# Will this change to a Trainium2 kernel pass its check?

The kernel runs 3 model parts in a row (loftr, citri, dsdec) on the 8 cores of one Trainium2 chip. It is written with Tile and Bass and kept as a source tree under src/, which a build step joins into one file. The check builds it, runs it in the instruction-level simulator with the race detector on, and compares the outputs with a reference. The source before the change passes.

## The change

~~~diff
--- a/src/citri/down.py
+++ b/src/citri/down.py
@@ -10,8 +10,9 @@
     k.nc.gpsimd.memset(a.pat[:, 0:6], 1.0).then_inc(k.pool, 1)
     k.nc.gpsimd.memset(a.pat[:, 6:7], 128.0).then_inc(k.pool, 1)
     k.nc.gpsimd.memset(a.pat[:, 7:14], 0.0).then_inc(k.pool, 1)
-    k.nc.sync.dma_start(out=a.brow[0:1, 0:2, :].rearrange("o i c -> o (i c)"), in_=k.ins["citri_b_down0"].rearrange("(o c) -> o c", o=1)).then_inc(k.small.bdown, 16)
     return n._replace(pool=n.pool + 3)
+def bias(k):
+    k.nc.sync.dma_start(out=k.a.brow[0:1, 0:2, :].rearrange("o i c -> o (i c)"), in_=k.ins["citri_b_down0"].rearrange("(o c) -> o c", o=1)).then_inc(k.small.bdown, 16)
 def rows(k, n, act):
     nc, a = k.nc, k.a
     out = [a.f32(BANK)[:, o * W:o * W + W] for o in range(8)]
--- a/src/citri/norm.py
+++ b/src/citri/norm.py
@@ -1,7 +1,7 @@
 from src.citri import conv
 from src.citri.config import ORDER, VEC
 from src.common import consts, norms
-def run(k, n, pe):
+def run(k, n, pe, wait, filled):
     nc, a = k.nc, k.a
     for i, (engine, copy, sem) in enumerate(((nc.scalar, nc.scalar.copy, k.act), (nc.vector, nc.vector.tensor_copy, k.dve), (nc.scalar, nc.scalar.copy, k.act))):
         engine.wait_ge(k.pe, pe - 2 + i)
@@ -12,10 +12,12 @@
     nc.tensor.wait_ge(k.act, n.act)
     nc.tensor.wait_ge(k.dve, n.dve)
     n = norms.mean(k, n, a.ones10[:], 2, 128, [a.ub[:, b, :] for b in range(8)], a.mu2[:])
-    consts.warm(k, 6, 24)
+    n = wait(n)
+    consts.warm(k, 6, 6)
     spans = (slice(0, 3), slice(3, 6), slice(6, 8))
     n = norms.center(k, n, [(src, a.c2[:, b, c], a.mu2[:, c], m) for i in range(3) for src, b, c, m in conv.parts(a, i)],
                      [(a.c2[:, s, :], a.c2q[:, s, :], 2 * i + 2) for i, s in enumerate(spans)])
+    n = filled(n)
     n = norms.deviation(k, n, a.ones10[:], 3, 128, [(a.c2q[:, b, :], n.act - 2 + b // 3) for b in range(8)], a.eps[:, 1:2], a.rs3[:])
     consts.warm(k, 6, 18)
     return norms.scale(k, n, a.c2, a.rs3[:], a.h3, 128, a.vc2, [VEC["g_a"] + b for b in ORDER])
--- a/src/citri/plan.py
+++ b/src/citri/plan.py
@@ -3,6 +3,6 @@
     "ones10 vc2 diag wup wdown wsq wex vr3 vc3 csb cs turn ub mu2 c2 c2q rs3 gb2 hid2 pat wq3 rot lat2 lat3 lat4 lat5 latT2 qs qpad whose "
 )
 PAIR = (
-    "ident brow pat y0o gb2 h3p psend vc2 wdown wsq ysb wuk wukT wkv lat3 lat4 lat5 latT3 latT4 latT5 "
+    "ident brow pat y0o gb2 h3p psend vc2 wdown wsq ysb wuk wukT wkv lat5 latT5 "
 )
 
--- a/src/common/arena.py
+++ b/src/common/arena.py
@@ -36,7 +36,7 @@
     ("x3f", [128, 8, 48], F32), ("x3", [128, 8, 48], BF), ("x3q", [128, 8, 48], BF), ("xg", [128, 16, 48], BF), ("r3", [128, 48], F32), ("r3c", [48, 1], F32),
     ("qn", [128, 2, 48], BF), ("qr", [64, 2, 48], BF), ("qs", [128, 8, 10, 6], BF), ("qall", [128, 8, 10, 6], BF), ("qpad", [128, 5, 6, 32], BF),
     ("kvs", [48, 72], BF), ("kvall", [6, 8, 72], BF), ("latn", [6, 576], BF), ("lsq", [6, 4], F32), ("krt", [64, 6], BF),
-    ("newT", [128, 5, 6], BF), ("P", [96, 2, 512], BF), ("smx", [96, 2, 8], F32), ("dg", [96, 2, 96], BF), ("PT", [128, 2, 4, 96], BF), ("pn", [96, 2, 6], BF), ("PTn", [6, 2, 96], BF), ("ctxT", [128, 4, 96], BF),
+    ("newT", [128, 5, 6], BF), ("P", [96, 2, 512], BF), ("smx", [96, 2, 8], F32), ("sown", [96, 2, 3], F32), ("snew", [96, 2], F32), ("dg", [96, 2, 96], BF), ("PT", [128, 2, 4, 96], BF), ("pn", [96, 2, 6], BF), ("PTn", [6, 2, 96], BF), ("ctxT", [128, 4, 96], BF),
     ("y2T", [128, 16, 48], BF), *((f"y2r{q}", [48, 512], BF) for q in range(4)), ("rotT", [64, 6, 512], BF),
 ]
 PSEND = [("psend", [128, 8, 128], BF)]
--- a/src/common/softmax.py
+++ b/src/common/softmax.py
@@ -11,9 +11,8 @@
     nc.scalar.wait_ge(k.dve, dve)
     nc.scalar.activation(out=out, in_=src, func=AF.Exp, scale=scale, bias=stats[:, 1:2], accum_out=stats[:, 2:3]).then_inc(k.act, 1)
     return n._replace(act=n.act + 1)
-def late(k, n, src, stats, scale, pe, dve):
+def late(k, n, src, stats, scale, dve):
     nc = k.nc
-    nc.vector.wait_ge(k.pe, pe)
     nc.vector.wait_ge(k.dve, dve)
     nc.vector.tensor_scalar(stats[:, 3:4], src, stats[:, 0:1], -scale, OP.max, OP.mult).then_inc(k.dve, 1)
     nc.scalar.wait_ge(k.dve, n.dve + 1)
--- a/src/dsdec/cache.py
+++ b/src/dsdec/cache.py
@@ -17,13 +17,15 @@
             cols = [slice(128 * (2 * h + c), 128 * (2 * h + c) + 128) for c in range(2)]
             transposes.turn(k, pair[h], ((k.a.lat[first + i][:, j, cols[c]], c * 512 + j * 128) for c in range(2) for j in range(4))).then_inc(k.pe, 1)
     return n._replace(pe=n.pe + 2 * len(banks))
-def copied(k, n, first, banks, pe):
+def copied(k, n, first, banks, pe, alone=False):
     nc = k.nc
+    act, dve = (nc.scalar, nc.scalar.copy, k.act), (nc.vector, nc.vector.tensor_copy, k.dve)
     for i, (*pair, _, _) in enumerate(banks):
-        for h, (engine, copy, sem) in enumerate(((nc.scalar, nc.scalar.copy, k.act), (nc.vector, nc.vector.tensor_copy, k.dve))):
+        for h, (engine, copy, sem) in enumerate((dve if alone else act, dve)):
             engine.wait_ge(k.pe, pe + 2 * i + h + 1)
             copy(k.a.latT[first + i][:, 2 * h:2 * h + 2, :].rearrange("p c s -> p (c s)"), k.a.bf(pair[h])).then_inc(sem, 1)
-    return n._replace(act=n.act + len(banks), dve=n.dve + len(banks))
+    m = len(banks)
+    return n._replace(act=n.act + (0 if alone else m), dve=n.dve + (2 * m if alone else m))
 def latents(k, n, first, banks):
     banks = [(x, y, n.act + left, n.dve + left) for x, y, left in banks]
     return copied(k, turned(k, n, first, banks), first, banks, n.pe)
--- a/src/dsdec/latent.py
+++ b/src/dsdec/latent.py
@@ -18,9 +18,9 @@
     nc.vector.tensor_copy(a.krt[:], a.bf(0)[0:64, 24:30]).then_inc(k.dve, 1)
     nc.vector.tensor_copy(a.newT[:, 0:4, :], a.bf(0)[:, 0:24].rearrange("p (c b) -> p c b", c=4)).then_inc(k.dve, 1)
     return n._replace(pe=n.pe + 1, act=n.act + 3, dve=n.dve + 3)
-def rotary(k, n):
+def rotary(k, n, part):
     nc, a = k.nc, k.a
-    nc.tensor.wait_ge(k.dve, n.dve - 1)
+    nc.tensor.wait_ge(k.dve, part)
     nc.tensor.matmul(a.f32(1)[0:64, 0:6], a.turn[:], a.krt[:], start=True, stop=True).then_inc(k.pe, 1)
     nc.vector.wait_ge(k.pe, n.pe + 1)
     nc.vector.tensor_copy(a.newT[0:64, 4, :], a.f32(1)[0:64, 0:6]).then_inc(k.dve, 1)
--- a/src/dsdec/plan.py
+++ b/src/dsdec/plan.py
@@ -3,7 +3,7 @@
     "ident eps e2r sq sqb vc2 gl wex x3f x3 x3q xg vc3 r3 r3c ones10 wq3 wkv qn qr turn wukT rot rotT wuv0 wuv1 wuv2 wuv3 wgate wdown hid2 precv yT y0o y1T "
 )
 ATTEND = (
-    "ones5 ident eps qall qpad kvall latn lsq gc krt turn latT0 latT1 latT2 latT3 latT4 latT5 rotT newT P smx dg PT whose pn PTn lat0 lat1 lat2 lat3 lat4 lat5 ctxT wuv0 wuv1 wuv2 "
+    "ones5 ident eps qall qpad kvall latn lsq gc krt turn latT0 latT1 latT2 latT3 latT4 latT5 rotT newT P smx sown snew dg PT whose pn PTn lat0 lat1 lat2 lat3 lat4 lat5 ctxT wuv0 wuv1 wuv2 "
     "wuv3 wo3 wupg fall "
 )
 PROJECT = (
--- a/src/dsdec/scores.py
+++ b/src/dsdec/scores.py
@@ -1,3 +1,5 @@
+from src.common.gemm import product
+from src.common.ops import AX, OP
 BANKS, NEW = (4, 6), 5
 def pack(k, n):
     for h, (copy, sem) in enumerate(((k.nc.vector.tensor_copy, k.dve), (k.nc.scalar.copy, k.act))):
@@ -7,7 +9,7 @@
 def span(k, t):
     return k.a.f32(BANKS[t])[0:96, :]
 def new_span(k, t):
-    return k.a.f32(NEW)[0:96, t:t + 1]
+    return k.a.snew[:, t:t + 1]
 def past(k, n, t, parts):
     nc, a = k.nc, k.a
     for c in parts:
@@ -19,15 +21,18 @@
         ins.then_inc(k.pe, 1)
         n = n._replace(pe=n.pe + 1)
     return n
-def new(k, n):
+def new(k, n, keys):
     nc, a = k.nc, k.a
-    nc.tensor.wait_ge(k.dve, n.dve)
+    nc.tensor.wait_ge(k.dve, keys)
     for t in range(2):
-        for i in range(3):
-            b = 3 * t + i
-            for c in range(5):
-                p = 128 if c < 4 else 64
-                ins = nc.tensor.matmul(new_span(k, t)[32 * i:32 * i + 32], a.qpad[0:p, c, b, :], a.newT[0:p, c, b:b + 1], start=c == 0, stop=c == 4)
+        s = slice(3 * t, 3 * t + 3)
+        pieces = [(a.qpad[0:p, c, s, :].rearrange("p b r -> p (b r)"), a.newT[0:p, c, s]) for c, p in enumerate((128, 128, 128, 128, 64))]
+        ins = product(k, a.f32(NEW)[0:96, s], pieces)
     ins.then_inc(k.pe, 1)
-    return n._replace(pe=n.pe + 1)
+    nc.vector.wait_ge(k.pe, n.pe + 1)
+    own = a.whose[:, 0, 0:3].unsqueeze(1).broadcast_to([96, 2, 3])
+    nc.vector.tensor_tensor(a.sown[:], a.f32(NEW)[0:96, 0:6].rearrange("p (t i) -> p t i", t=2), own, OP.mult).then_inc(k.dve, 1)
+    nc.vector.wait_ge(k.dve, n.dve + 1)
+    nc.vector.tensor_reduce(a.snew[:], a.sown[:], AX.X, OP.add).then_inc(k.dve, 1)
+    return n._replace(pe=n.pe + 1, dve=n.dve + 2)
 
--- a/src/dsdec/weights.py
+++ b/src/dsdec/weights.py
@@ -5,8 +5,8 @@
     return softmax.maximum(k, n, span(k, t), k.a.smx[:, t, :], SCALE, pe)
 def powers(k, n, t, dve):
     return softmax.powers(k, n, span(k, t), k.a.P[:, t, :], k.a.smx[:, t, :], SCALE, dve)
-def late(k, n, t, pe, dve):
-    return softmax.late(k, n, new_span(k, t), k.a.smx[:, t, :], SCALE, pe, dve)
+def late(k, n, t, dve):
+    return softmax.late(k, n, new_span(k, t), k.a.smx[:, t, :], SCALE, dve)
 def factors(k, n, t, act):
     a = k.a
     return softmax.factors(k, n, a.smx[:, t, :], act, ((a.dg[:, t, :], a.ident[0:96, 0:96], 4), (a.pn[:, t, :], a.whose[:, t, :], 5)))
--- a/src/loftr/mlp.py
+++ b/src/loftr/mlp.py
@@ -3,7 +3,7 @@
 from src.loftr.config import NP, VEC
 from src.loftr.plan import WMDOWN, WMUP
 from src.common.gemm import block, product
-def norm(k, n):
+def norm(k, n, wait, filled):
     nc, a = k.nc, k.a
     half = [a.f32(5 + h)[:, 0:2 * NP].rearrange("p (b c) -> p b c", b=2) for h in range(2)]
     nc.vector.wait_ge(k.pe, n.pe - 1)
@@ -15,9 +15,10 @@
     nc.tensor.wait_ge(k.act, n.act)
     nc.tensor.wait_ge(k.dve, n.dve)
     n = norms.mean(k, n, a.ones5[:], 7, NP, [a.x1b[:, b, :] for b in range(4)], a.mu1[:])
-    consts.warm(k, 1, 16)
+    n = wait(n)
     n = norms.center(k, n, [(half[h], a.c1[:, 2 * h:2 * h + 2, :], a.mu1[:], 2) for h in range(2)],
                      [(a.c1[:, 2 * h:2 * h + 2, :], a.c1q[:, 2 * h:2 * h + 2, :], h + 1) for h in range(2)])
+    n = filled(n)
     n = norms.deviation(k, n, a.ones5[:], 0, NP, [(a.c1q[:, b, :], n.act - 1 + b // 2) for b in range(4)], a.eps[:, 0:1], a.rs2[:])
     consts.warm(k, 1, 16)
     return norms.scale(k, n, a.c1, a.rs2[:], a.h2, NP, a.vc1, [VEC["g_m"] + b for b in range(4)])
--- a/src/loftr/plan.py
+++ b/src/loftr/plan.py
@@ -4,6 +4,6 @@
     "gc csb lat0 lat1 latT0 latT1 "
 )
 DENSE = (
-    "ident e0 eps edge sall sn sd qT neg mixT x brow wo x1b ones5 mu1 c1 c1q rs2 h2 gb1 vc1 wmup hid1 wmdown y0c y0o "
+    "ident e0 eps edge latT3 latT4 sall sn sd qT neg mixT x brow wo x1b ones5 mu1 c1 c1q rs2 h2 gb1 vc1 wmup hid1 wmdown y0c y0o "
 )
 
--- a/src/schedule.py
+++ b/src/schedule.py
@@ -36,6 +36,12 @@
         n = state.blank(k, n)
         close(k, n, "state")
     return n
+def between(k, b, bank):
+    before = []
+    def wait(n):
+        before.append(n.pe)
+        return cache.turned(k, n, b, (bank,))
+    return wait, lambda n: cache.copied(k, n, b, (bank,), before[0], alone=True)
 def second(k, n):
     a = k.a
     with section(k, "dense", "0123", plan1.DENSE + plan2.DENSE, ("h3", 1, "h3 wuk", "4567"), ("y0r", 3, "y0r")):
@@ -53,17 +59,18 @@
         n = state.total(k, n)
         n = query.mix(k, n)
         n = o = oproj.run(k, n)
-        n = mlp.norm(k, n)
+        n = mlp.norm(k, n, *between(k, 3, (3, 4, 0, 0)))
         n = mlp.up(k, n)
         n = vectors.turn(k, n)
         n = mlp.down(k, n)
         stream.run(k, plan1.WMUP, load.weights(k, "w_mup", "w_mdown"))
         stream.run(k, plan2.WUP, load2.second(k, o.pe))
+        down.bias(k)
         n, ready = conv.edges(k, n)
         n = conv.run(k, n, ready, lambda n: out.copy(k, out.turn(k, n), n.pe + 1, k.mark.y0r))
         c = n.pe
         n = vectors.blank(k, n)
-        n = norm2.run(k, n, c)
+        n = norm2.run(k, n, c, *between(k, 4, (4, 5, 0, 0)))
         k.nc.vector.wait_ge(k.dve, n.dve)
         k.nc.vector.nop().then_inc(k.mark.h3, 1)
         n = u = up.run(k, n, True)
@@ -77,7 +84,7 @@
         load3.latent(k)
         n = vectors.pad(k, n, k.a.wgate)
         n = cache.keys(k, n, 4)
-        n = cache.latents(k, n, 3, ((6, 7, 0), (5, 4, 0), (6, 7, 1)))
+        n = cache.latents(k, n, 5, ((6, 7, 0),))
         before = n.act
         n = up.run(k, n, False, free, down.rows(k, n, before))
         n = n._replace(pe=n.pe + 1)
@@ -119,16 +126,16 @@
         n = u = scores.past(k, n, 0, range(5))
         n = latent.norm(k, n)
         n = scores.past(k, n, 1, range(2))
-        n = latent.rotary(k, n)
-        n = m = weights.maximum(k, n, 0, u.pe)
+        n = m = weights.maximum(k, n._replace(dve=n.dve), 0, u.pe)
+        n = r = latent.rotary(k, n, m.dve - 3)
+        n = e = weights.powers(k, n, 0, m.dve)
+        n = scores.new(k, n, r.dve)
         n = v = scores.past(k, n, 1, range(2, 5))
-        n = w = scores.new(k, n._replace(dve=m.dve - 2))._replace(dve=m.dve)
-        n = e = weights.powers(k, n, 0, m.dve)
-        n = q = weights.late(k, n, 0, w.pe, m.dve)
+        n = q = weights.late(k, n, 0, n.dve)
         n = x = weights.maximum(k, n, 1, v.pe)
         n = f = weights.factors(k, n, 0, q.act)
         n = weights.powers(k, n, 1, x.dve)
-        n = z = weights.late(k, n, 1, w.pe, x.dve)
+        n = z = weights.late(k, n, 1, x.dve)
         n = weights.turn(k, n, 0, f.dve)
         n = g = weights.factors(k, n, 1, z.act)
         n = weights.turn(k, n, 1, g.dve)
~~~

## Review

Nothing has been printed yet beyond the change itself, which moves two latent transposes into the norm gaps, moves a bias load and reshapes the new-token scores. This look asks in what order src/schedule.py runs its sections and which steps stand around the moved ones.

~~~text
$ cat -n src/schedule.py | sed -n '1,80p'
1	from src.citri import conv, down, gate, pair, up
2	from src.citri import load as load2
3	from src.citri import norm as norm2
4	from src.citri import out as out2
5	from src.citri import plan as plan2
6	from src.common import consts, rows, stream
7	from src.common.kernel import START
8	from src.common.sections import close, section, solo
9	from src.dsdec import cache, context, final, latent, scores, vectors, weights
10	from src.dsdec import down as down3
11	from src.dsdec import load as load3
12	from src.dsdec import mlp as mlp3
13	from src.dsdec import oproj as oproj3
14	from src.dsdec import plan as plan3
15	from src.dsdec import query as query3
16	from src.loftr import kv, load, mlp, norm, oproj, out, query, state
17	from src.loftr import plan as plan1
18	def first(k):
19	    with section(k, "state", "01234567", plan1.STATE, ("state", 4, "ssend")):
20	        load.start(k)
21	        n = consts.fixed(k, START)
22	        k.nc.tensor.wait_ge(k.dve, 1)
23	        consts.warm(k, 3, 60)
24	        n, ready = norm.run(k, n)
25	        n = p = kv.project(k, n, ready)
26	        consts.warm(k, 5, 12)
27	        n = kv.counts(k, n)
28	        n = kv.activate(k, n, p.pe)
29	        n = kv.state(k, n, k.mark.state)
30	        n = query.project(k, n)
31	        n = cache.latents(k, n, 0, ((2, 3, 0), (6, 7, 0)))
32	        n = load2.taps(k, n)
33	        n = load2.columns(k, n)
34	        n = load.columns(k, n)
35	        n = consts.means(k, n)
36	        n = state.blank(k, n)
37	        close(k, n, "state")
38	    return n
39	def second(k, n):
40	    a = k.a
41	    with section(k, "dense", "0123", plan1.DENSE + plan2.DENSE, ("h3", 1, "h3 wuk", "4567"), ("y0r", 3, "y0r")):
42	        stream.behind(k, 1)
43	        n = vectors.columns(k, n)
44	        n = mlp.bias(k, n)
45	        n = norm2.bias(k, n)
46	        n = conv.diagonals(k, n, range(8))
47	        n = down.begin(k, n)
48	        stream.run(k, plan3.LAT[2], [load3.cache(k, 2)])
49	        stream.run(k, plan1.WO, load.weights(k, "w_o"))
50	        stream.run(k, plan3.LAT[3], [*(load3.cache(k, b) for b in range(3, 6)), load3.keys(k)])
51	        n = cache.latents(k, n, 2, ((1, 6, 0),))
52	        consts.warm(k, 5, 16)
53	        n = state.total(k, n)
54	        n = query.mix(k, n)
55	        n = o = oproj.run(k, n)
56	        n = mlp.norm(k, n)
57	        n = mlp.up(k, n)
58	        n = vectors.turn(k, n)
59	        n = mlp.down(k, n)
60	        stream.run(k, plan1.WMUP, load.weights(k, "w_mup", "w_mdown"))
61	        stream.run(k, plan2.WUP, load2.second(k, o.pe))
62	        n, ready = conv.edges(k, n)
63	        n = conv.run(k, n, ready, lambda n: out.copy(k, out.turn(k, n), n.pe + 1, k.mark.y0r))
64	        c = n.pe
65	        n = vectors.blank(k, n)
66	        n = norm2.run(k, n, c)
67	        k.nc.vector.wait_ge(k.dve, n.dve)
68	        k.nc.vector.nop().then_inc(k.mark.h3, 1)
69	        n = u = up.run(k, n, True)
70	        stream.run(k, plan3.WQ, load3.second(k, c))
71	        close(k, n, "dense")
72	    k.tc.no_sync_barrier()
73	    return n, [u.act - 3 + b for b in range(4)]
74	def half(k, n, free):
75	    with section(k, "pair", "0123", plan2.PAIR, ("gate", 3, "e2s hid2 wup wgate", "4567")):
76	        stream.behind(k, 2)
77	        load3.latent(k)
78	        n = vectors.pad(k, n, k.a.wgate)
79	        n = cache.keys(k, n, 4)
80	        n = cache.latents(k, n, 3, ((6, 7, 0), (5, 4, 0), (6, 7, 1)))
~~~

The lines showed the order: section dense loads lat3 to lat5 through plan3.LAT at line 50, then mlp.norm at 56, mlp.up at 57, norm2.run at 66, and section pair runs the latents of 3, 4 and 5 at 80. The next question is which steps follow in section pair and in the attention section.

~~~text
$ cat -n src/schedule.py | sed -n '80,159p'
80	        n = cache.latents(k, n, 3, ((6, 7, 0), (5, 4, 0), (6, 7, 1)))
81	        before = n.act
82	        n = up.run(k, n, False, free, down.rows(k, n, before))
83	        n = n._replace(pe=n.pe + 1)
84	        n = gate.sums(k, n, k.mark.gate)
85	        m, act = n, n.act
86	        n = down.partial(k, n, range(1), act)
87	        n = gate.squeeze(k, n, k.mark.gate)
88	        n = down.partial(k, n, range(1, 8), act)
89	        close(k, n, "pair")
90	    return n
91	def third(k, n):
92	    a = k.a
93	    with section(k, "gate", "01234567", plan3.GATE, ("kvs", 1, "kvs"), ("qs", 2, "qs"), ("y1r", 1, "y1r")):
94	        stream.behind(k, 3)
95	        stream.run(k, plan3.WUV, load3.third(k))
96	        n = down.own(k, n, range(6))
97	        n = gate.excite(k, n)
98	        n = w = down.own(k, n, range(6, 8))
99	        n = gate.forward(k, n)
100	        n = f = query3.norm(k, n)
101	        n = h = down.scaled(k, n, w.pe)
102	        n = query3.project(k, n, f, k.mark.kvs)
103	        n = query3.absorb(k, n, k.mark.qs)
104	        k.nc.tensor.wait_ge(k.mark.qs, 2)
105	        n = g = down.gated(k, n, h.act)
106	        n = cache.rotary(k, n, (1, 2, 3))
107	        n = out2.turn(k, n, g.dve, k.mark.y1r)
108	        close(k, n, "gate")
109	    return n
110	def fourth(k, n):
111	    with section(k, "attend", "0123456", plan3.ATTEND, ("mixs", 1, "mixs")):
112	        stream.behind(k, 4)
113	        stream.run(k, plan3.WO, load3.fourth(k))
114	        n = p = scores.pack(k, n)
115	        n = final.blank(k, n)
116	        n = vectors.pad(k, n, k.a.wupg)
117	        k.nc.tensor.wait_ge(k.act, p.act)
118	        k.nc.tensor.wait_ge(k.dve, p.dve)
119	        n = u = scores.past(k, n, 0, range(5))
120	        n = latent.norm(k, n)
121	        n = scores.past(k, n, 1, range(2))
122	        n = latent.rotary(k, n)
123	        n = m = weights.maximum(k, n, 0, u.pe)
124	        n = v = scores.past(k, n, 1, range(2, 5))
125	        n = w = scores.new(k, n._replace(dve=m.dve - 2))._replace(dve=m.dve)
126	        n = e = weights.powers(k, n, 0, m.dve)
127	        n = q = weights.late(k, n, 0, w.pe, m.dve)
128	        n = x = weights.maximum(k, n, 1, v.pe)
129	        n = f = weights.factors(k, n, 0, q.act)
130	        n = weights.powers(k, n, 1, x.dve)
131	        n = z = weights.late(k, n, 1, w.pe, x.dve)
132	        n = weights.turn(k, n, 0, f.dve)
133	        n = g = weights.factors(k, n, 1, z.act)
134	        n = weights.turn(k, n, 1, g.dve)
135	        n = context.context(k, n)
136	        n = context.mix(k, n, k.mark.mixs)
137	        consts.warm(k, 3, 24)
138	        close(k, n, "attend")
139	    return n
140	def run(k):
141	    a = k.a
142	    n = first(k)
143	    state.gather(k)
144	    stream.release(k)
145	    n, free = second(k, n)
146	    with solo(k, "rows0", k.y0[:, :], a.y0r[:]):
147	        rows.send(k, out.places(k, k.y0), k.far.y0, k.sent.y0)
148	        k.nc.gpsimd.nop().then_inc(k.mark.rows0, 1)
149	    k.tc.no_sync_barrier()
150	    pair.norm(k)
151	    stream.release(k)
152	    n = half(k, n, free)
153	    gate.gather(k)
154	    stream.release(k)
155	    pair.parts(k, n)
156	    got = []
157	    query3.scatter(k, lambda: got.append(third(k, n)))
158	    (n,) = got
159	    stream.release(k)
~~~

Line 50 of src/schedule.py hands the loads of lat3 to lat5 to stream.run, and section() takes the tile lists with marks. This look asks what src/common/sections.py does with the tiles of a list and what close orders.

~~~text
$ cat -n src/common/sections.py | sed -n '1,80p'
1	CLOSERS = 4
2	def section(k, name, banks, names, *ready):
3	    done = {(getattr(k.fin, name), CLOSERS): k.a.pick(names, banks)} | {(getattr(k.mark, m), value): k.a.pick(*what) for m, value, *what in ready}
4	    return k.tc.tile_critical(name=name, done=done)
5	def solo(k, mark, *tensors):
6	    return k.tc.tile_critical(name=mark, done={(getattr(k.mark, mark), 1): list(tensors)})
7	def close(k, n, name):
8	    for engine, sem, count in ((k.nc.tensor, k.pe, n.pe), (k.nc.scalar, k.act, n.act), (k.nc.vector, k.dve, n.dve), (k.nc.gpsimd, k.pool, n.pool)):
9	        engine.wait_ge(sem, count)
10	        engine.nop().then_inc(getattr(k.fin, name), 1)
~~~

The change adds the tiles sown and snew to the table in src/common/arena.py and moves latT3 and latT4 between the lists. This look asks where that file puts each tile in SBUF.

~~~text
$ cat -n src/common/arena.py | sed -n '1,80p'
1	from src.common.ops import BF, F32
2	BASE, END = 16640, 229344
3	BANKS = 8
4	def lay(base, *items):
5	    out = {}
6	    for name, shape, dtype in items:
7	        size = 4 if dtype == F32 else 2
8	        for n in shape[1:]:
9	            size *= n
10	        out[name] = (base, shape, dtype)
11	        base += -(-size // 32) * 32
12	    return out, base
13	CONST = [
14	    ("ident", [128, 128], BF), ("ones5", [128, 128], BF), ("ones10", [128, 128], BF), ("ones11", [128, 128], BF),
15	    ("e0", [128, 182], BF), ("edge", [128, 4], F32), ("eps", [128, 4], F32), ("brow", [128, 4, 512], BF),
16	    ("vr1", [8, 128], BF), ("vr1b", [20, 128], BF), ("vc1", [128, 28], F32), ("vr2", [88, 128], BF), ("vr2b", [57, 128], BF), ("vc2", [128, 145], F32),
17	    ("vr3", [32, 128], BF), ("vc3", [128, 32], F32), ("turn", [64, 64], BF), ("gc", [6, 512], BF),
18	    ("whose", [96, 2, 6], BF), ("cs", [64, 2], F32), ("csb", [64, 2], BF),
19	]
20	ACT1 = [
21	    ("x", [128, 2, 512], BF), ("xh", [128, 2, 512], BF), ("st1", [128, 2, 6], F32), ("mv1", [128, 2, 2], F32), ("rs1", [128, 2], F32),
22	    ("hT", [128, 4, 182], BF), ("neg", [128, 2, 512], F32), ("ek", [128, 2, 512], BF), ("kk", [128, 2, 512], BF), ("vv", [128, 2, 4, 129], BF),
23	    ("ssend", [128, 4, 65], BF), ("sall", [128, 8, 260], BF), ("sn", [128, 4, 128], BF), ("sd", [128, 4, 128], BF),
24	    ("qT", [128, 4, 182], BF), ("mixT", [128, 4, 182], BF), ("x1b", [128, 4, 182], BF), ("c1", [128, 4, 182], BF), ("c1q", [128, 4, 182], BF),
25	    ("mu1", [128, 182], F32), ("rs2", [128, 182], F32), ("h2", [128, 4, 183], BF), ("gb1", [128, 8], F32), ("hid1", [128, 8, 182], BF),
26	]
27	KEEP = [("y0c", [128, 4, 182], BF), ("y0o", [128, 4, 128], BF), ("y0r", [128, 2, 512], BF)]
28	ACT2 = [
29	    ("ub", [128, 8, 128], BF), ("c2", [128, 8, 128], BF), ("c2q", [128, 8, 128], BF), ("mu2", [128, 128], F32), ("rs3", [128, 128], F32),
30	    ("h3", [128, 8, 129], BF), ("gb2", [128, 8], F32), ("h3p", [128, 8, 129], BF),
31	    ("hid2", [128, 8, 2, 132], BF), ("pat", [128, 14], BF), ("precv", [128, 8, 128], BF), ("yT", [128, 8, 128], BF), ("ysb", [128, 8], BF),
32	    ("e2s", [128, 121], BF), ("e2r", [128, 8, 121], BF), ("sq", [128, 4], F32), ("sqb", [128, 1], BF), ("gl", [128, 3, 8], F32),
33	    ("y1T", [128, 8, 128], BF), ("y1r", [128, 1024], BF),
34	]
35	ACT3 = [
36	    ("x3f", [128, 8, 48], F32), ("x3", [128, 8, 48], BF), ("x3q", [128, 8, 48], BF), ("xg", [128, 16, 48], BF), ("r3", [128, 48], F32), ("r3c", [48, 1], F32),
37	    ("qn", [128, 2, 48], BF), ("qr", [64, 2, 48], BF), ("qs", [128, 8, 10, 6], BF), ("qall", [128, 8, 10, 6], BF), ("qpad", [128, 5, 6, 32], BF),
38	    ("kvs", [48, 72], BF), ("kvall", [6, 8, 72], BF), ("latn", [6, 576], BF), ("lsq", [6, 4], F32), ("krt", [64, 6], BF),
39	    ("newT", [128, 5, 6], BF), ("P", [96, 2, 512], BF), ("smx", [96, 2, 8], F32), ("dg", [96, 2, 96], BF), ("PT", [128, 2, 4, 96], BF), ("pn", [96, 2, 6], BF), ("PTn", [6, 2, 96], BF), ("ctxT", [128, 4, 96], BF),
40	    ("y2T", [128, 16, 48], BF), *((f"y2r{q}", [48, 512], BF) for q in range(4)), ("rotT", [64, 6, 512], BF),
41	]
42	PSEND = [("psend", [128, 8, 128], BF)]
43	ACT3B = [
44	    ("mixs", [128, 16, 6], BF), ("mixall", [128, 8, 96], BF), ("os", [128, 2, 48], BF), ("oall", [128, 8, 96], BF),
45	    ("xn", [128, 16, 48], F32), ("xnq", [128, 16, 48], BF), ("xg2", [128, 16, 48], BF), ("r4", [128, 48], F32),
46	    ("gt", [128, 3, 48], F32), ("tt", [128, 3, 48], F32), ("ut", [128, 3, 48], F32), ("hid3", [128, 3, 48], BF), ("fs", [128, 96], BF),
47	]
48	W1 = [("wk", [128, 4, 512], BF), ("wv", [128, 4, 512], BF), ("wq", [128, 4, 512], BF), ("wo", [128, 4, 512], BF)]
49	W1B = [("wdown", [128, 8, 1024], BF)]
50	W1C = [("wupg", [128, 16, 384], BF)]
51	W2 = [("wmup", [128, 4, 1024], BF), ("wmdown", [128, 8, 512], BF)]
52	W2B = [("wgate", [128, 16, 384], BF), ("hidall", [128, 8, 144], BF), ("fall", [128, 8, 96], BF)]
53	W3 = [("wup", [128, 8, 1024], BF)]
54	W3B = [(f"wuv{b}", [128, 2048], BF) for b in range(4)]
55	W4 = [(f"latT{b}", [128, 4, 512], BF) for b in range(3)]
56	DIAG = [("diag", [128, 8, 11, 128], BF)]
57	DIAGB = [("wq3", [128, 16, 384], BF), ("wo3", [128, 16, 256], BF)]
58	DIAGC = [("wdown3", [128, 24, 256], BF)]
59	OWN = [*((f"latT{b}", [128, 4, 512], BF) for b in range(3, 6)), ("wsq", [128, 8, 128], BF), ("wex", [128, 1024], BF), *((f"lat{b}", [128, 4, 512], BF) for b in range(6)),
60	       ("rot", [128, 6, 4, 64], BF),
61	       ("wkv", [128, 16, 72], BF), ("wuk", [128, 4, 2, 128], BF), ("wukT", [128, 2, 512], BF)]
62	def plan():
63	    spots, marks = {}, {}
64	    def put(mark, base, items, room=None):
65	        got, end = lay(base, *items)
66	        assert room is None or end <= base + room, (mark, end - base, room)
67	        spots.update(got)
68	        marks[mark] = end
69	        return end
70	    a = put("const", BASE, CONST)
71	    b = max(put("act1", a, ACT1), put("act3", a, ACT3))
72	    c = put("keep", b, KEEP)
73	    d = put("act2", c, ACT2)
74	    put("psend", spots["c2"][0], PSEND, 2048)
75	    put("act3b", c, ACT3B, 12832)
76	    e = put("w1", d, W1)
77	    put("w1b", d, W1B, e - d)
78	    put("w1c", d, W1C, e - d)
79	    f = put("w2", e, W2)
80	    put("w2b", e, W2B, f - e)
~~~

The change puts sown and snew behind smx in ACT3, the table at lines 35 to 41 of src/common/arena.py, and line 71 takes the larger of ACT1 and ACT3. Now brow: who writes, reads and waits for it and for bdown?

~~~text
$ grep -rnE 'brow|bdown|latT\[|a\.lat\[|\(k, [a-z.]*lat|whose|def bf|def f32|def pick|"(own|act3|w3|diag|psend)|def (warm|product)' src
src/citri/down.py:13:    k.nc.sync.dma_start(out=a.brow[0:1, 0:2, :].rearrange("o i c -> o (i c)"), in_=k.ins["citri_b_down0"].rearrange("(o c) -> o c", o=1)).then_inc(k.small.bdown, 16)
src/citri/down.py:26:            nc.tensor.wait_ge(k.small.bdown, 16)
src/citri/down.py:29:                nc.tensor.matmul(out[i], a.brow[:, i // 4, i % 4 * 128:i % 4 * 128 + 128], a.pat[:], start=i == 0, stop=False, skip_group_check=True)
src/citri/plan.py:3:    "ones10 vc2 diag wup wdown wsq wex vr3 vc3 csb cs turn ub mu2 c2 c2q rs3 gb2 hid2 pat wq3 rot lat2 lat3 lat4 lat5 latT2 qs qpad whose "
src/citri/plan.py:6:    "ident brow pat y0o gb2 h3p psend vc2 wdown wsq ysb wuk wukT wkv lat3 lat4 lat5 latT3 latT4 latT5 "
src/common/arena.py:15:    ("e0", [128, 182], BF), ("edge", [128, 4], F32), ("eps", [128, 4], F32), ("brow", [128, 4, 512], BF),
src/common/arena.py:18:    ("whose", [96, 2, 6], BF), ("cs", [64, 2], F32), ("csb", [64, 2], BF),
src/common/arena.py:42:PSEND = [("psend", [128, 8, 128], BF)]
src/common/arena.py:56:DIAG = [("diag", [128, 8, 11, 128], BF)]
src/common/arena.py:71:    b = max(put("act1", a, ACT1), put("act3", a, ACT3))
src/common/arena.py:74:    put("psend", spots["c2"][0], PSEND, 2048)
src/common/arena.py:75:    put("act3b", c, ACT3B, 12832)
src/common/arena.py:81:    h = put("w3", f, W3)
src/common/arena.py:82:    put("w3b", f, W3B, h - f)
src/common/arena.py:84:    g = put("diag", f, DIAG)
src/common/arena.py:85:    put("diagb", f, DIAGB, g - f)
src/common/arena.py:86:    put("diagc", f, DIAGC, 12288)
src/common/arena.py:87:    put("own", g, OWN)
src/common/arena.py:99:    def pick(self, names, banks=""):
src/common/arena.py:101:    def f32(self, i):
src/common/arena.py:103:    def bf(self, i):
src/common/gemm.py:1:def product(k, out, pieces, start=True, stop=True, shared=False):
src/common/consts.py:9:    for t, v in ((a.ones5[:], 1 / 512), (a.brow[:], 0.0), (a.e0[:], 0.0)):
src/common/consts.py:22:def warm(k, bank, count):
src/common/kernel.py:8:SMALL = "gains taps citri dsdec edge x0 x1 loftr keys values issued latent bdown"
src/common/kernel.py:22:        self.far, self.sent, self.own = sems("far", ROWS, fresh=True), sems("sent", ROWS + " pair"), sems("own", "y0 y1")
src/loftr/query.py:13:            ins = product(k, out, [(block(a.brow, 2, b), a.e0[:])] + [(block(a.wq, i, b), a.hT[:, i, :]) for i in range(4)])
src/loftr/kv.py:10:            product(k, out, [(a.e0[:, 0:m], a.brow[:, i, :], (sem, 32))] +
src/loftr/plan.py:3:    "ident ones5 ones10 ones11 e0 eps edge x vr1 vr1b brow vc1 xh st1 mv1 rs1 hT neg ek kk vv qT sn sd wk wv wq vr2 vr2b vc2 gl vr3 "
src/loftr/plan.py:7:    "ident e0 eps edge sall sn sd qT neg mixT x brow wo x1b ones5 mu1 c1 c1q rs2 h2 gb1 vc1 wmup hid1 wmdown y0c y0o "
src/loftr/load.py:14:        engine.dma_start(out=a.brow[0:1, i, :], in_=ins["loftr_" + name].rearrange("(o c) -> o c", o=1)).then_inc(sem, 16)
src/loftr/oproj.py:13:        add(b, a.brow[:, 3, c], a.e0[:])
src/dsdec/plan.py:6:    "ones5 ident eps qall qpad kvall latn lsq gc krt turn latT0 latT1 latT2 latT3 latT4 latT5 rotT newT P smx dg PT whose pn PTn lat0 lat1 lat2 lat3 lat4 lat5 ctxT wuv0 wuv1 wuv2 "
src/dsdec/vectors.py:32:    k.nc.vector.memset(a.whose[:], 0.0).then_inc(k.dve, 1)
src/dsdec/vectors.py:36:            k.nc.vector.memset(a.whose[32 * i:32 * i + 32, t, 3 * t + i:3 * t + i + 1], 1.0).then_inc(k.dve, 1)
src/dsdec/weights.py:12:    return softmax.factors(k, n, a.smx[:, t, :], act, ((a.dg[:, t, :], a.ident[0:96, 0:96], 4), (a.pn[:, t, :], a.whose[:, t, :], 5)))
src/dsdec/cache.py:18:            transposes.turn(k, pair[h], ((k.a.lat[first + i][:, j, cols[c]], c * 512 + j * 128) for c in range(2) for j in range(4))).then_inc(k.pe, 1)
src/dsdec/cache.py:25:            copy(k.a.latT[first + i][:, 2 * h:2 * h + 2, :].rearrange("p c s -> p (c s)"), k.a.bf(pair[h])).then_inc(sem, 1)
src/dsdec/scores.py:16:            keys = a.latT[b][:, c, :] if c < 4 else a.rotT[:, b, :]
src/dsdec/load.py:2:    return k.a.lat[b][:], k.ins["dsdec_lat_past"][b].rearrange("(p j) c -> p j c", p=128), ()
(41 lines in all)
~~~

Section order and tile table are known, but the guards of the two moved transposes are not. This look asks which semaphores src/dsdec/cache.py waits on before the PE reads lat and before it overwrites the banks, and what counts the copies expect.

~~~text
$ cat -n src/dsdec/cache.py | sed -n '1,55p'
1	from src.common import stream
2	from src.dsdec.plan import LAT, ROT, WUK
3	from src.common import transposes
4	def keys(k, n, bank):
5	    nc, a = k.nc, k.a
6	    stream.wait(nc.tensor, k, WUK)
7	    transposes.turn(k, bank, ((a.wuk[:, c, h, :], h * 512 + c * 128) for h in range(2) for c in range(4))).then_inc(k.pe, 1)
8	    nc.vector.wait_ge(k.pe, n.pe + 1)
9	    nc.vector.tensor_copy(a.wukT[:].rearrange("p h c -> p (h c)"), a.bf(bank)).then_inc(k.dve, 1)
10	    return n._replace(pe=n.pe + 1, dve=n.dve + 1)
11	def turned(k, n, first, banks):
12	    for i, (*pair, act, dve) in enumerate(banks):
13	        for h in range(2):
14	            k.nc.tensor.wait_ge(*((k.dve, dve) if h else (k.act, act)))
15	            if h == 0:
16	                stream.wait(k.nc.tensor, k, LAT[first + i])
17	            cols = [slice(128 * (2 * h + c), 128 * (2 * h + c) + 128) for c in range(2)]
18	            transposes.turn(k, pair[h], ((k.a.lat[first + i][:, j, cols[c]], c * 512 + j * 128) for c in range(2) for j in range(4))).then_inc(k.pe, 1)
19	    return n._replace(pe=n.pe + 2 * len(banks))
20	def copied(k, n, first, banks, pe):
21	    nc = k.nc
22	    for i, (*pair, _, _) in enumerate(banks):
23	        for h, (engine, copy, sem) in enumerate(((nc.scalar, nc.scalar.copy, k.act), (nc.vector, nc.vector.tensor_copy, k.dve))):
24	            engine.wait_ge(k.pe, pe + 2 * i + h + 1)
25	            copy(k.a.latT[first + i][:, 2 * h:2 * h + 2, :].rearrange("p c s -> p (c s)"), k.a.bf(pair[h])).then_inc(sem, 1)
26	    return n._replace(act=n.act + len(banks), dve=n.dve + len(banks))
27	def latents(k, n, first, banks):
28	    banks = [(x, y, n.act + left, n.dve + left) for x, y, left in banks]
29	    return copied(k, turned(k, n, first, banks), first, banks, n.pe)
30	def rotary(k, n, banks):
31	    nc, a = k.nc, k.a
32	    stream.wait(nc.tensor, k, ROT)
33	    for i in range(3):
34	        bank = a.bf(banks[i])
35	        transposes.turn(k, banks[i], ((a.rot[:, 2 * i + b, j, :], b * 512 + j * 128) for b in range(2) for j in range(4))).then_inc(k.pe, 1)
36	        engine, copy, sem = ((nc.scalar, nc.scalar.copy, k.act) if i == 1 else (nc.vector, nc.vector.tensor_copy, k.dve))
37	        engine.wait_ge(k.pe, n.pe + i + 1)
38	        copy(a.rotT[:, 2 * i:2 * i + 2, :].rearrange("p b s -> p (b s)"), bank[0:64, :]).then_inc(sem, 1)
39	    return n._replace(pe=n.pe + 3, act=n.act + 1, dve=n.dve + 2)
~~~

The change puts transposes between norms.mean and norms.center and copies between center and deviation, so the counts inside the norm helpers decide. This look asks which counts mean, center, deviation and scale in src/common/norms.py wait on.

~~~text
$ cat -n src/common/norms.py | sed -n '1,60p'
1	from src.common.ops import AF, OP, spread
2	from src.common.gemm import product
3	def mean(k, n, ones, bank, width, rounded, mu):
4	    nc = k.nc
5	    out = k.a.f32(bank)[:, 0:width]
6	    product(k, out, ((ones, r) for r in rounded)).then_inc(k.pe, 1)
7	    nc.scalar.wait_ge(k.pe, n.pe + 1)
8	    nc.scalar.copy(mu, out).then_inc(k.act, 1)
9	    return n._replace(pe=n.pe + 1, act=n.act + 1)
10	def center(k, n, parts, squares):
11	    nc = k.nc
12	    nc.vector.wait_ge(k.act, n.act)
13	    for src, out, mu, m in parts:
14	        nc.vector.tensor_tensor(out, src, spread(mu, 1, m), OP.subtract).then_inc(k.dve, 1)
15	    for src, out, after in squares:
16	        nc.scalar.wait_ge(k.dve, n.dve + after)
17	        nc.scalar.activation(out=out, in_=src, func=AF.Square).then_inc(k.act, 1)
18	    return n._replace(act=n.act + len(squares), dve=n.dve + len(parts))
19	def deviation(k, n, ones, bank, width, squares, eps, rstd):
20	    nc = k.nc
21	    out = k.a.f32(bank)[:, 0:width]
22	    product(k, out, ((ones, s, (k.act, after)) for s, after in squares)).then_inc(k.pe, 1)
23	    nc.scalar.wait_ge(k.pe, n.pe + 1)
24	    nc.scalar.activation(out=rstd, in_=out, func=AF.Ln, bias=eps).then_inc(k.act, 1)
25	    nc.scalar.wait_ge(k.act, n.act + 1)
26	    nc.scalar.activation(out=rstd, in_=rstd, func=AF.Exp, scale=-0.5).then_inc(k.act, 1)
27	    return n._replace(pe=n.pe + 1, act=n.act + 2)
28	def scale(k, n, c, rstd, out, width, vectors, gains):
29	    nc = k.nc
30	    nc.vector.wait_ge(k.act, n.act)
31	    for b, g in enumerate(gains):
32	        nc.vector.scalar_tensor_tensor(out[:, b, 0:width], c[:, b, :], vectors[:, g:g + 1], rstd, OP.mult, OP.mult).then_inc(k.dve, 1)
33	    return n._replace(dve=n.dve + len(gains))
~~~

src/dsdec/cache.py lines 14 to 18 guard the banks with caller counts, which are 0 in the moved pieces; norms.center, which reads its sources, stands behind the transposes in the program. Hazards: banks 4 and 5 against convolution sums; banks 3 and 4 in loftr; banks 6 and 7 in pair; LAT waits; attention counts; bdown. Which banks does src/citri/conv.py fill?

~~~text
$ cat -n src/citri/conv.py | sed -n '1,75p'
1	from src.citri.config import CONV_N, FIRST, ORDER, OWN_IN, OWN_OUT, TAPS
2	from src.common.ops import OP, spread
3	from src.common.gemm import product
4	BANKS = (0, 1, 7)
5	def diagonals(k, n, blocks):
6	    for b in blocks:
7	        taps = k.a.vc2[:, 0:88].rearrange("p (j b) -> p j b", b=8)[:, :, b]
8	        k.nc.gpsimd.affine_select(out=k.a.diag[:, b], in_=spread(taps, 2, 128), compare_op=OP.is_equal, fill=0.0, base=0,
9	                                  pattern=[[0, TAPS], [-1, 128]], channel_multiplier=1).then_inc(k.pool, 1)
10	    return n._replace(pool=n.pool + len(blocks))
11	def edges(k, n):
12	    nc, a = k.nc, k.a
13	    early, late = (128, 5, 2), (122, 6, 3)
14	    for engine, sem, h, (first, m, e) in ((nc.gpsimd, k.pool, 0, early), (nc.gpsimd, k.pool, 0, late), (nc.vector, k.dve, 1, early), (nc.gpsimd, k.pool, 1, late)):
15	        cols = a.y0c[:, 2 * h:2 * h + 2, first:first + m]
16	        engine.wait_ge(*((k.act, n.act) if h else (k.dve, n.dve)))
17	        engine.tensor_scalar(cols, cols, a.edge[:, e:e + 1], None, OP.mult).then_inc(sem, 1)
18	    at = 0
19	    for first, m in OWN_IN:
20	        nc.gpsimd.tensor_copy(a.y0o[:, :, at:at + m], a.y0c[:, :, first:first + m]).then_inc(k.pool, 1)
21	        at += m
22	    ready = (((k.pool, n.pool + 2),), ((k.pool, n.pool + 3), (k.dve, n.dve + 1)))
23	    return n._replace(dve=n.dve + 1, pool=n.pool + 5), ready
24	def run(k, n, ready, half):
25	    nc, a = k.nc, k.a
26	    for s, b in enumerate(ORDER):
27	        for sem, value in ready[s // 4] if s % 4 == 0 else ():
28	            nc.tensor.wait_ge(sem, value)
29	        out = a.f32(BANKS[s // 3])[:, (s % 3) * CONV_N:(s % 3 + 1) * CONV_N]
30	        ins = product(k, out, ((a.diag[:, b, j, :], a.y0c[:, b % 4, FIRST + j:FIRST + j + CONV_N]) for j in range(TAPS)))
31	        if s in (2, 5, 7):
32	            ins.then_inc(k.pe, 1)
33	            n = n._replace(pe=n.pe + 1)
34	        if s == 4:
35	            n = half(n)
36	    return n
37	def parts(a, i):
38	    out, at, m = [], 0, (3, 3, 2)[i]
39	    bank = a.f32(BANKS[i])[:, 0:m * CONV_N].rearrange("p (b c) -> p b c", b=m)
40	    for first, n in OWN_OUT:
41	        out.append((bank[:, :, first:first + n], slice(3 * i, 3 * i + m), slice(at, at + n), m))
42	        at += n
43	    return out
~~~

The norm helpers keep act, dve and pe counts relative, so the moved copies fit the counts read; PSUM users are still open. This look asks which banks, BANK constants and counts with fixed offsets the source uses in the up, down, gate and out steps.

~~~text
$ grep -rnE '^BANK|BANKS? =|a\.(f32|bf)\((BANK|[0-9a-z]+( [+%*-] ?[0-9a-z]+)*)\)|n\.(dve|act) - |warm\(k|free\[' src
src/citri/down.py:7:W, BANK = 14, 5
src/citri/down.py:17:    out = [a.f32(BANK)[:, o * W:o * W + W] for o in range(8)]
src/citri/down.py:39:        out = a.f32(o % 4)[:, 0:128]
src/citri/norm.py:11:    consts.warm(k, 2, 8)
src/citri/norm.py:15:    consts.warm(k, 6, 24)
src/citri/norm.py:19:    n = norms.deviation(k, n, a.ones10[:], 3, 128, [(a.c2q[:, b, :], n.act - 2 + b // 3) for b in range(8)], a.eps[:, 1:2], a.rs3[:])
src/citri/norm.py:20:    consts.warm(k, 6, 18)
src/citri/gate.py:10:    y = a.f32(BANK)[:, 0:8 * W].rearrange("p (b j c) -> p b j c", b=8, j=2)
src/citri/gate.py:22:    out = a.f32(4)[:, 0:1]
src/citri/gate.py:41:        ins = nc.tensor.matmul(a.f32(4)[:, o:o + 1], a.wex[:, o * 128:o * 128 + 128], a.sqb[:], start=True, stop=True)
src/citri/gate.py:44:    nc.vector.tensor_tensor(a.gl[:, 1, :], a.f32(4)[:, 0:8], a.vc2[:, VEC["b_ex"]:VEC["b_ex"] + 8], OP.add).then_inc(k.dve, 1)
src/citri/conv.py:4:BANKS = (0, 1, 7)
src/citri/up.py:13:        out = a.f32(o % 4)
src/citri/up.py:15:            nc.tensor.wait_ge(k.act, n.act + o - 3 if o >= 4 else free[o])
src/citri/up.py:16:        ready = [[(k.dve, n.dve - 7 + i), stream.landed(k, WUP + b // 4)] if own and o == 0 else [] for i, b in enumerate(ORDER)]
src/citri/out.py:5:        ins = nc.tensor.transpose(a.bf(6)[:, b * 128:b * 128 + 128], a.y1T[:, b, :], a.ident[:])
src/citri/out.py:8:    nc.scalar.copy(a.y1r[:], a.bf(6)).then_inc(mark, 1)
src/schedule.py:23:        consts.warm(k, 3, 60)
src/schedule.py:26:        consts.warm(k, 5, 12)
src/schedule.py:52:        consts.warm(k, 5, 16)
src/schedule.py:137:        consts.warm(k, 3, 24)
src/schedule.py:176:        consts.warm(k, 3, 32)
src/schedule.py:185:        consts.warm(k, 6, 24)
src/schedule.py:193:        consts.warm(k, 1, 30)
src/common/arena.py:3:BANKS = 8
src/common/consts.py:22:def warm(k, bank, count):
src/common/consts.py:24:        k.nc.tensor.matmul(k.a.f32(bank)[:, 0:128], k.a.ones5[:], k.a.ones5[:], start=True, stop=True)
src/common/consts.py:45:    nc.scalar.activation(out=out, in_=a.bf(bank)[:, 0:count], func=AF.Copy).then_inc(k.act, 1)
src/common/transposes.py:4:        ins = k.nc.tensor.transpose(k.a.bf(bank)[0:m, at:at + n], src, k.a.ident[0:n, 0:n])
src/common/norms.py:5:    out = k.a.f32(bank)[:, 0:width]
src/common/norms.py:21:    out = k.a.f32(bank)[:, 0:width]
src/loftr/norm.py:47:    consts.warm(k, 3, 14)
src/loftr/norm.py:50:    consts.warm(k, 3, 12)
src/loftr/query.py:12:            out = a.f32(4 + h)[:, (b % 2) * NP:(b % 2) * NP + NP]
src/loftr/query.py:17:        nc.vector.tensor_scalar(a.neg[:, h, 0:2 * NP], a.f32(4 + h)[:, 0:2 * NP], 0.0, None, OP.min).then_inc(k.dve, 1)
src/loftr/query.py:24:        nc.vector.scalar_tensor_tensor(out, a.f32(4 + h)[:, 0:2 * NP], 0.0, ek, OP.max, OP.add).then_inc(k.dve, 1)
src/loftr/query.py:31:                nc.tensor.wait_ge(k.act, n.act - 1 + i)
src/loftr/query.py:32:                nc.tensor.wait_ge(k.dve, n.dve - 1 + i)
src/loftr/query.py:34:                ins = nc.tensor.matmul(a.f32(bank + h)[:, (g % 2) * NP:(g % 2) * NP + NP], w[:, g, :], a.qT[:, g, :], start=True, stop=True)
src/loftr/query.py:38:        nc.scalar.activation(out=den, in_=a.f32(3 + h)[:, 0:2 * NP], func=AF.Ln, scale=SMALL, bias=a.eps[:, 2:3]).then_inc(k.act, 1)
(86 lines in all)
~~~

The transposes now wait in section dense through stream.wait with LAT of first plus i. This look asks what stream.wait in src/common/stream.py compares and how run and behind gate the loads.

~~~text
$ cat -n src/common/stream.py | sed -n '1,60p'
1	from src.common.kernel import RING
2	def run(k, first, loads):
3	    sp = k.nc.sync
4	    for i, (out, src, credits) in enumerate(loads, first):
5	        if i >= RING:
6	            sp.wait_ge(k.ring[i % RING], 16 * (i // RING))
7	        for sem, value in credits:
8	            sp.wait_ge(sem, value)
9	        sp.dma_start(out=out, in_=src).then_inc(k.ring[i % RING], 16)
10	def landed(k, i):
11	    return k.ring[i % RING], 16 * (i // RING + 1)
12	def wait(engine, k, i):
13	    engine.wait_ge(*landed(k, i))
14	def release(k):
15	    k.tc.no_sync_barrier()
16	    k.nc.gpsimd.nop().then_inc(k.go, 1)
17	    k.tc.no_sync_barrier()
18	def behind(k, i):
19	    k.nc.sync.wait_ge(k.go, i)
~~~

src/citri/conv.py line 4 showed sums in banks 0, 1 and 7, so latT4's banks 4 and 5 spare them; stream.wait compares a ring count, and in stream.run lines 5 and 6 wait for the ring and lines 7 and 8 on credits. The bank list came back cut. Which banks and waits have mlp.norm, up and down in src/loftr/mlp.py around latT3's copies?

~~~text
$ cat -n src/loftr/mlp.py | sed -n '1,70p'
1	from src.common import consts, norms, stream
2	from src.common.ops import AF, OP
3	from src.loftr.config import NP, VEC
4	from src.loftr.plan import WMDOWN, WMUP
5	from src.common.gemm import block, product
6	def norm(k, n):
7	    nc, a = k.nc, k.a
8	    half = [a.f32(5 + h)[:, 0:2 * NP].rearrange("p (b c) -> p b c", b=2) for h in range(2)]
9	    nc.vector.wait_ge(k.pe, n.pe - 1)
10	    nc.vector.tensor_copy(a.x1b[:, 0:2, :], half[0]).then_inc(k.dve, 1)
11	    nc.scalar.wait_ge(k.pe, n.pe)
12	    nc.scalar.copy(a.x1b[:, 2:4, :], half[1]).then_inc(k.act, 1)
13	    n = n._replace(act=n.act + 1, dve=n.dve + 1)
14	    consts.warm(k, 1, 6)
15	    nc.tensor.wait_ge(k.act, n.act)
16	    nc.tensor.wait_ge(k.dve, n.dve)
17	    n = norms.mean(k, n, a.ones5[:], 7, NP, [a.x1b[:, b, :] for b in range(4)], a.mu1[:])
18	    consts.warm(k, 1, 16)
19	    n = norms.center(k, n, [(half[h], a.c1[:, 2 * h:2 * h + 2, :], a.mu1[:], 2) for h in range(2)],
20	                     [(a.c1[:, 2 * h:2 * h + 2, :], a.c1q[:, 2 * h:2 * h + 2, :], h + 1) for h in range(2)])
21	    n = norms.deviation(k, n, a.ones5[:], 0, NP, [(a.c1q[:, b, :], n.act - 1 + b // 2) for b in range(4)], a.eps[:, 0:1], a.rs2[:])
22	    consts.warm(k, 1, 16)
23	    return norms.scale(k, n, a.c1, a.rs2[:], a.h2, NP, a.vc1, [VEC["g_m"] + b for b in range(4)])
24	def bias(k, n):
25	    k.nc.vector.wait_ge(k.act, n.act)
26	    k.nc.vector.tensor_copy(k.a.h2[:, :, NP:NP + 1], k.a.vc1[:, VEC["b_m"]:VEC["b_m"] + 4].unsqueeze(2)).then_inc(k.dve, 1)
27	    return n._replace(dve=n.dve + 1)
28	def up(k, n):
29	    nc, a = k.nc, k.a
30	    stream.wait(nc.tensor, k, WMUP)
31	    for o in range(8):
32	        out = a.f32(1 + o % 4)
33	        if o >= 4:
34	            nc.tensor.wait_ge(k.act, n.act + o - 3)
35	        product(k, out[:, 0:NP + 1], ((block(a.wmup, i, o), a.h2[:, i, :], *[(k.dve, n.dve - 3 + i)] * (o == 0)) for i in range(4))).then_inc(k.pe, 1)
36	        at = VEC["b_mup"] + o
37	        nc.vector.wait_ge(k.pe, n.pe + o + 1)
38	        nc.vector.tensor_tensor(a.gb1[:, o:o + 1], out[:, NP:NP + 1], a.vc1[:, at:at + 1], OP.add).then_inc(k.dve, 1)
39	        nc.scalar.wait_ge(k.dve, n.dve + o + 1)
40	        nc.scalar.activation(out=a.hid1[:, o, :], in_=out[:, 0:NP], func=AF.Gelu_apprx_tanh, bias=a.gb1[:, o:o + 1]).then_inc(k.act, 1)
41	    return n._replace(pe=n.pe + 8, act=n.act + 8, dve=n.dve + 8)
42	def down(k, n):
43	    nc, a = k.nc, k.a
44	    stream.wait(nc.tensor, k, WMDOWN)
45	    nc.scalar.preload_act_table_set("natural_log_exp_and_others")
46	    for o in range(4):
47	        at = (o % 2) * NP
48	        out = a.f32(5 + o // 2)[:, at:at + NP]
49	        ins = product(k, out, ((block(a.wmdown, i, o), a.hid1[:, i, :], *[(k.act, n.act - 7 + i)] * (o == 0)) for i in range(8)), start=False, shared=True)
50	        if o % 2:
51	            ins.then_inc(k.pe, 1)
52	    for o in range(4):
53	        src = a.f32(5 + o // 2)[:, (o % 2) * NP:(o % 2) * NP + NP]
54	        bias = a.vc1[:, VEC["b_mdown"] + o:VEC["b_mdown"] + o + 1]
55	        (nc.vector, nc.scalar)[o // 2].wait_ge(k.pe, n.pe + o // 2 + 1)
56	        if o < 2:
57	            nc.vector.tensor_scalar(a.y0c[:, o, :], src, bias, None, OP.add).then_inc(k.dve, 1)
58	        else:
59	            nc.scalar.activation(out=a.y0c[:, o, :], in_=src, func=AF.Identity, bias=bias).then_inc(k.act, 1)
60	    return n._replace(pe=n.pe + 2, act=n.act + 2, dve=n.dve + 2)
~~~

The lines read so far leave open what the copies marked y0r read and on which engine, how tensor_reduce takes its arguments, what broadcast_to and AX look like, how softmax counts its steps, and how LAT is numbered. This look asks for those lines over the whole source.

~~~text
$ grep -rnE 'y0r\b|a\.y0o|tensor_reduce|AX\b|broadcast_to|stats\[|LAT\b.* = |RING =|\.snew|\.sown' src
src/citri/down.py:63:        nc.vector.scalar_tensor_tensor(a.y1T[:, o, :], a.precv[:, o, :], a.gl[:, 2, o:o + 1], a.y0o[:, o % 4, :], OP.mult, OP.add).then_inc(k.dve, 1)
src/citri/gate.py:5:from src.common.ops import AF, AX, OP, spread
src/citri/gate.py:12:    nc.gpsimd.tensor_copy(a.e2s[:, X].rearrange("p (b c) -> p b c", b=4), a.y0o[:, :, NEXT]).then_inc(mark, 1)
src/citri/gate.py:15:        nc.vector.tensor_reduce(a.ysb[:], y[:, :, :, 6], AX.X, OP.add).then_inc(k.dve, 1)
src/citri/gate.py:31:    nc.vector.tensor_reduce(a.sq[:, 0:1], a.e2r[:, :, SQ], AX.X, OP.add).then_inc(k.dve, 1)
src/citri/conv.py:20:        nc.gpsimd.tensor_copy(a.y0o[:, :, at:at + m], a.y0c[:, :, first:first + m]).then_inc(k.pool, 1)
src/schedule.py:41:    with section(k, "dense", "0123", plan1.DENSE + plan2.DENSE, ("h3", 1, "h3 wuk", "4567"), ("y0r", 3, "y0r")):
src/schedule.py:63:        n = conv.run(k, n, ready, lambda n: out.copy(k, out.turn(k, n), n.pe + 1, k.mark.y0r))
src/schedule.py:146:    with solo(k, "rows0", k.y0[:, :], a.y0r[:]):
src/schedule.py:164:    with solo(k, "y0", k.y0[:, :], a.y0r[:]):
src/common/arena.py:27:KEEP = [("y0c", [128, 4, 182], BF), ("y0o", [128, 4, 128], BF), ("y0r", [128, 2, 512], BF)]
src/common/ops.py:5:AX = mybir.AxisListType
src/common/ops.py:10:    return ap.broadcast_to(shape)
src/common/softmax.py:1:from src.common.ops import AF, AX, OP
src/common/softmax.py:5:    nc.vector.reduce_max(stats[:, 0:1], src, AX.X).then_inc(k.dve, 1)
src/common/softmax.py:7:    nc.vector.tensor_scalar(stats[:, 1:2], stats[:, 0:1], -scale, None, OP.mult).then_inc(k.dve, 1)
src/common/softmax.py:12:    nc.scalar.activation(out=out, in_=src, func=AF.Exp, scale=scale, bias=stats[:, 1:2], accum_out=stats[:, 2:3]).then_inc(k.act, 1)
src/common/softmax.py:18:    nc.vector.tensor_scalar(stats[:, 3:4], src, stats[:, 0:1], -scale, OP.max, OP.mult).then_inc(k.dve, 1)
src/common/softmax.py:20:    nc.scalar.activation(out=stats[:, 4:5], in_=stats[:, 0:1], func=AF.Exp, scale=scale, bias=stats[:, 3:4]).then_inc(k.act, 1)
src/common/softmax.py:21:    nc.scalar.activation(out=stats[:, 5:6], in_=src, func=AF.Exp, scale=scale, bias=stats[:, 3:4]).then_inc(k.act, 1)
src/common/softmax.py:26:    nc.vector.scalar_tensor_tensor(stats[:, 6:7], stats[:, 2:3], stats[:, 4:5], stats[:, 5:6], OP.mult, OP.add).then_inc(k.dve, 1)
src/common/softmax.py:28:    nc.vector.reciprocal(stats[:, 7:8], stats[:, 6:7]).then_inc(k.dve, 1)
src/common/softmax.py:31:        nc.vector.tensor_scalar(out, src, stats[:, 7:8], stats[:, c:c + 1], OP.mult, OP.mult).then_inc(k.dve, 1)
src/common/kernel.py:7:RING = 8
src/common/kernel.py:10:MARKS = "state gate kvs qs mixs os hid3 pair y0 rows0 y0r y1r h3 parts rows1 y1 out0 out1 out2 out3"
src/loftr/kv.py:16:        k.nc.vector.tensor_copy(k.a.vv[:m, t, :, 64:65], k.a.edge[:m, t:t + 1].unsqueeze(1).broadcast_to([m, 4, 1])).then_inc(k.dve, 1)
src/loftr/state.py:17:    nc.scalar.activation(out=a.sd[0:64, :, 0:64], in_=p[0:64, :, 64:65].broadcast_to([64, 4, 64]), func=AF.Copy).then_inc(k.act, 1)
src/loftr/state.py:18:    nc.vector.tensor_copy(a.sd[64:128, :, 64:128], p[64:128, :, 0:1].broadcast_to([64, 4, 64])).then_inc(k.dve, 1)
src/loftr/out.py:13:        k.nc.vector.tensor_copy(k.a.y0r[row:row + m, min(i, 1), :], k.a.bf(bank)[:m, at:at + 512]).then_inc(mark, 1)
src/loftr/out.py:16:    return [[(every[96 + 116 * r:212 + 116 * r, :], k.a.y0r[0:116, 0, :]), (every[12 * r:12 * r + 12, :], k.a.y0r[32:44, 1, :]),
src/loftr/out.py:17:               (every[1024 + 32 * r:1056 + 32 * r, :], k.a.y0r[0:32, 1, :])] for r in range(8)]
src/dsdec/plan.py:1:LAT, WUK, WQ, ROT, WUV, WGATE, WO, WUP, WDOWN = (1, 2, 3, 5, 6, 7), 8, 16, 17, 18, 22, 23, 24, 25
src/dsdec/vectors.py:6:    sp.dma_start(out=a.gc[:], in_=ins["dsdec_g_c"].rearrange("(o c) -> o c", o=1).broadcast_to([6, 512])).then_inc(k.small.dsdec, 16)
~~~

src/loftr/mlp.py line 35 showed that mlp.up waits for the h2 writes, which follow latT3's copies; the last look put all printed y0r copies on the DVE (src/loftr/out.py line 13) and maximum at two DVE increments, but did not show the bank of out.turn. The next question is how the check of the changed kernel ends.

## Verdict

1. Two latent transposes move into norm gaps, the bias load moves later, and new-token scores pass through sown and snew.
2. Loftr: mlp.py lines 15-16 make the PE wait for act and dve before banks 3 and 4 are written. Residual halves lie in 5 and 6 (line 8). mlp.up reuses 3 and 4 after h2 (line 35), which the DVE writes after both copies.
3. Citri: conv.py line 4 holds sums in 0, 1, 7; latT4 takes 4, 5. The bank of out.turn was not read; its copies run on the DVE ahead of the awaited dve count, so this stays open but likely harmless.
4. Counts: norms.py lines 10-27 are relative; copied(alone) adds dve and leaves act.
5. Loads: LAT[3], LAT[4] are 5 and 6, RING is 8, load.py line 2 gives no credits, so neither waits for a ring slot.
6. Pair: cache.py line 14 awaits the keys copy of bank 4 before bank 7 is filled.
7. Bias: down.py line 26 awaits bdown; the load stays in dense.
8. Attention: maximum adds two DVE steps (softmax.py lines 5, 7), so m.dve - 3 equals the old n.dve - 1, the krt copy. late awaits a count that includes the reduce. Multiplying by whose keeps the own column, and argument order matches gate.py line 15.
9. The weightiest risk, overwritten banks, likely comes out clean.

Forecast: passes.

## The check

~~~text
tile_stack_loftr_citri_dsdec.py: 49 modules, 1635 lines
Relative error of output 0 in the simulator: 2.717e-03
Relative error of output 1 in the simulator: 4.004e-03
Relative error of output 2 in the simulator: 4.575e-03
1 passed
~~~

## What the pass rests on

The changed kernel passed, so the answer held, but the bank of out.turn in src/loftr/out.py had stayed open. This look asks which bank turn writes there, which engine copies it out, and so whether bank 4 or 5 of the moved latT4 transposes meets that data.

~~~text
$ cat -n src/loftr/out.py | sed -n '1,20p'
1	from src.citri.config import OWN_IN
2	from src.common import transposes
3	C = (150, 32)
4	PIECES = ((OWN_IN[0], 3, 0, 0), (C, 4, 0, 0), (OWN_IN[1], 4, 512, 32))
5	def turn(k, n):
6	    for (first, m), bank, at, _ in PIECES:
7	        ins = transposes.turn(k, bank, ((k.a.y0c[:, b, first:first + m], at + b * 128) for b in range(4)))
8	    ins.then_inc(k.pe, 1)
9	    return n._replace(pe=n.pe + 1)
10	def copy(k, n, pe, mark):
11	    k.nc.vector.wait_ge(k.pe, pe)
12	    for i, ((_, m), bank, at, row) in enumerate(PIECES):
13	        k.nc.vector.tensor_copy(k.a.y0r[row:row + m, min(i, 1), :], k.a.bf(bank)[:m, at:at + 512]).then_inc(mark, 1)
14	    return n
15	def places(k, every):
16	    return [[(every[96 + 116 * r:212 + 116 * r, :], k.a.y0r[0:116, 0, :]), (every[12 * r:12 * r + 12, :], k.a.y0r[32:44, 1, :]),
17	               (every[1024 + 32 * r:1056 + 32 * r, :], k.a.y0r[0:32, 1, :])] for r in range(8)]
~~~

This look asks what the functions f32 and bf in src/common/arena.py return and how the tensors are made and picked for a section.

~~~text
$ cat -n src/common/arena.py | sed -n '80,112p'
80	    put("w2b", e, W2B, f - e)
81	    h = put("w3", f, W3)
82	    put("w3b", f, W3B, h - f)
83	    f = put("w4", h, W4)
84	    g = put("diag", f, DIAG)
85	    put("diagb", f, DIAGB, g - f)
86	    put("diagc", f, DIAGC, 12288)
87	    put("own", g, OWN)
88	    return spots, marks
89	class Arena:
90	    def __init__(self, nc):
91	        spots, marks = plan()
92	        0 and print({k: v - BASE for k, v in marks.items()}, "room", END - BASE)
93	        self.slab = nc.alloc_sbuf_tensor("slab", [128, (END - BASE) // 2 - 64], BF)
94	        for name, (offset, shape, dtype) in spots.items():
95	            setattr(self, name, nc.alloc_sbuf_tensor_at(name, shape, dtype, offset=offset))
96	        self.lat, self.latT, self.wuv = ([getattr(self, f"{name}{b}") for b in range(count)] for name, count in (("lat", 6), ("latT", 6), ("wuv", 4)))
97	        self.y2r = [getattr(self, f"y2r{q}") for q in range(4)]
98	        self.bank = [nc.alloc_psum_tensor(f"bank{i}", [128, 512], F32) for i in range(BANKS)]
99	    def pick(self, names, banks=""):
100	        return [getattr(self, n)[:] for n in names.split()] + [self.bank[int(b)][:] for b in banks]
101	    def f32(self, i):
102	        return self.bank[i][:]
103	    def bf(self, i):
104	        return self.bank[i][:].bitcast(BF)
~~~

A wrong bank would set PE transposes against the reads of norms.center in section dense. This look asks what src/citri/norm.py now does between the ub copies, the mean, the transposes and the centring, line by line, to see if anything orders them.

~~~text
$ cat -n src/citri/norm.py | sed -n '1,30p'
1	from src.citri import conv
2	from src.citri.config import ORDER, VEC
3	from src.common import consts, norms
4	def run(k, n, pe, wait, filled):
5	    nc, a = k.nc, k.a
6	    for i, (engine, copy, sem) in enumerate(((nc.scalar, nc.scalar.copy, k.act), (nc.vector, nc.vector.tensor_copy, k.dve), (nc.scalar, nc.scalar.copy, k.act))):
7	        engine.wait_ge(k.pe, pe - 2 + i)
8	        for src, b, c, m in conv.parts(a, i):
9	            copy(a.ub[:, b, c], src).then_inc(sem, 1)
10	    n = n._replace(act=n.act + 4, dve=n.dve + 2)
11	    consts.warm(k, 2, 8)
12	    nc.tensor.wait_ge(k.act, n.act)
13	    nc.tensor.wait_ge(k.dve, n.dve)
14	    n = norms.mean(k, n, a.ones10[:], 2, 128, [a.ub[:, b, :] for b in range(8)], a.mu2[:])
15	    n = wait(n)
16	    consts.warm(k, 6, 6)
17	    spans = (slice(0, 3), slice(3, 6), slice(6, 8))
18	    n = norms.center(k, n, [(src, a.c2[:, b, c], a.mu2[:, c], m) for i in range(3) for src, b, c, m in conv.parts(a, i)],
19	                     [(a.c2[:, s, :], a.c2q[:, s, :], 2 * i + 2) for i, s in enumerate(spans)])
20	    n = filled(n)
21	    n = norms.deviation(k, n, a.ones10[:], 3, 128, [(a.c2q[:, b, :], n.act - 2 + b // 3) for b in range(8)], a.eps[:, 1:2], a.rs3[:])
22	    consts.warm(k, 6, 18)
23	    return norms.scale(k, n, a.c2, a.rs3[:], a.h3, 128, a.vc2, [VEC["g_a"] + b for b in ORDER])
24	def bias(k, n):
25	    k.nc.vector.wait_ge(k.act, n.act)
26	    bias = k.a.vc2[:, VEC["b_a"]:VEC["b_a"] + 8].rearrange("p (h q) -> p q h", h=2)
27	    k.nc.vector.tensor_copy(k.a.h3[:, :, 128].rearrange("p (q h) -> p q h", h=2), bias).then_inc(k.dve, 1)
28	    return n._replace(dve=n.dve + 1)
~~~

The lines showed one PSUM tensor per bank under both views, out.turn in banks 3 and 4 with its copies on the DVE, and no wait between the latT4 transposes and norms.center. The question is whether the choice of bank 5 keeps the convolution sums safe, tested by putting bank 7 in its place.

norms.center on the DVE reads the convolution sums of banks 0, 1 and 7 after the mean, while the PE makes the two latT4 transposes. The DVE waits for the copy of the mean on the scalar engine and for no transpose. Safety therefore rests on transposing into banks that hold no sums, 4 and 5. With bank 7 for the second half, the PE overwrites the last sums with nothing to order it against their reading, so the race detector should report a data race on bank7 in section dense.

~~~diff
--- a/src/schedule.py
+++ b/src/schedule.py
@@ -70,7 +70,7 @@
         n = conv.run(k, n, ready, lambda n: out.copy(k, out.turn(k, n), n.pe + 1, k.mark.y0r))
         c = n.pe
         n = vectors.blank(k, n)
-        n = norm2.run(k, n, c, *between(k, 4, (4, 5, 0, 0)))
+        n = norm2.run(k, n, c, *between(k, 4, (4, 7, 0, 0)))
         k.nc.vector.wait_ge(k.dve, n.dve)
         k.nc.vector.nop().then_inc(k.mark.h3, 1)
         n = u = up.run(k, n, True)
~~~

~~~text
tile_stack_loftr_citri_dsdec.py: 49 modules, 1635 lines
E   concourse.bass_interp.WorkerRaceCondition: Worker process crashed during simulation: 2 (exit code 1), 3 (exit code 1), 5 (exit code 1), 6 (exit code 1), 7 (exit code 1), 8 (exit code 1)
E   Worker 2 raised bass_rust.PsumBankConflict: PSUM bank conflict (core 1): DVE READ(bank7) and the earlier PE WRITE(bank7) both use PSUM bank 7, partitions 0-31, and nothing orders them: the earlier instruction is PE instruction #509 and engine DVE is only synchronized with PE instructions through #493. Two engines may not access one 2048-byte PSUM bank within the same 32-partition quadrant at the same time, reads included and whether or not their bytes overlap (here partitions 0-127 on PE and 0-127 on DVE): the bank is one single-ported RAM per partition and the hardware does not arbitrate. On trn2 the NEFF runs to completion and NRT reports TRAINIUM_NC_ERROR_TYPE_PSUM_COLLISION (NRT_EXEC_COMPLETED_WITH_ERR, code 1004), a colliding read can return corrupted data and a colliding Activation or DVE write is mostly dropped; measured for every pairing of a PE write, an Activation read or write and a DVE read or write in one block, clean across quadrants and across banks. Order the two with a semaphore wait, or put them on different banks. (neuron-cc's scheduler fences such pairs, in a 
E   Prior Instruction I-1193 :  PE Matmult out=[dt.bfloat16@bank7_set+896:[[1024, 128], [1, 128]]] in=[dt.bfloat16@timed_kernel/ident_94_set:[[128, 128], [1, 128]], dt.bfloat16@timed_kernel/lat4_240_set+1920:[[2048, 128], [1, 128]]] start_tensor_calc=True stop_tensor_calc=True is_transpose=True tile_size=(128, 128) tile_position=(0, 0)  update:S[at_pe]++1 layer=timed_kernel
E   Current Instruction I-1205 : DVE TensorTensor out=[dt.bfloat16@timed_kernel/c2_175_set+768:[[1024, 128], [128, 2], [1, 116]]] in=[dt.float32@bank7_set:[[512, 128], [139, 2], [1, 116]], dt.float32@timed_kernel/mu2_177_set:[[128, 128], [0, 2], [1, 116]]] op=AluOpType.subtract  update:S[at_dve]++1 layer=timed_kernel
E   Prior WRITE AP: PhysicalAccessPattern(ap=[[1024, 128], [1, 128]], offset=896, dtype=dt.bfloat16, dynamic_ap_info=None, memref='bank7', memsetref='bank7_set', shape_register=None, bass_ap=None)
E   Current READ AP: PhysicalAccessPattern(ap=[[512, 128], [139, 2], [1, 116]], offset=0, dtype=dt.float32, dynamic_ap_info=None, memref='bank7', memsetref='bank7_set', shape_register=None, bass_ap=None)
E   Prior Instruction Traceback:
E     File "test_sim_stack_loftr_citri_dsdec.py", line 1161, in test_tile_stack_loftr_citri_dsdec
E       _rtest()
E     File "test_sim_stack_loftr_citri_dsdec.py", line 867, in test_tile_stack_loftr_citri_dsdec
E       _ret = tile_stack_loftr_citri_dsdec_kernel(tc, ins, outs)
E     File "src/main.py:9, in tile_stack_loftr_citri_dsdec_kernel
E       schedule__run(common_kernel__Kernel(tc, ins, outs))
E     File "src/schedule.py:152, in schedule__run
E       n, free = schedule__second(k, n)
E     File "src/schedule.py:73, in schedule__second
E       n = citri_norm__run(k, n, c, *schedule__between(k, 4, (4, 7, 0, 0)))
E     File "src/citri/norm.py:15, in citri_norm__run
E       n = wait(n)
E     File "src/schedule.py:43, in wait
E       return dsdec_cache__turned(k, n, b, (bank,))
E     File "src/dsdec/cache.py:18, in dsdec_cache__turned
E       common_transposes__turn(k, pair[h], ((k.a.lat[first + i][:, j, cols[c]], c * 512 + j * 128) for c in range(2) for j in range(4))).then_inc(k.pe, 1)
E     File "src/common/transposes.py:4, in common_transposes__turn
E       ins = k.nc.tensor.transpose(k.a.bf(bank)[0:m, at:at + n], src, k.a.ident[0:n, 0:n])
E   Current Instruction Traceback:
E     File "test_sim_stack_loftr_citri_dsdec.py", line 1161, in test_tile_stack_loftr_citri_dsdec
E       _rtest()
E     File "test_sim_stack_loftr_citri_dsdec.py", line 867, in test_tile_stack_loftr_citri_dsdec
E       _ret = tile_stack_loftr_citri_dsdec_kernel(tc, ins, outs)
E     File "src/main.py:9, in tile_stack_loftr_citri_dsdec_kernel
E       schedule__run(common_kernel__Kernel(tc, ins, outs))
E     File "src/schedule.py:152, in schedule__run
E       n, free = schedule__second(k, n)
E     File "src/schedule.py:73, in schedule__second
E       n = citri_norm__run(k, n, c, *schedule__between(k, 4, (4, 7, 0, 0)))
E     File "src/citri/norm.py:18, in citri_norm__run
E       n = common_norms__center(k, n, [(src, a.c2[:, b, c], a.mu2[:, c], m) for i in range(3) for src, b, c, m in citri_conv__parts(a, i)],
E     File "src/common/norms.py:14, in common_norms__center
E       nc.vector.tensor_tensor(out, src, common_ops__spread(mu, 1, m), common_ops__OP.subtract).then_inc(k.dve, 1)
E   (The other workers' errors are in this exception's `raised`, and on stderr.)
1 failed
~~~

## Why

In src/citri/norm.py the latT4 transposes stand on the PE between norms.mean and norms.center. The DVE subtractions of center read sums in banks 0, 1 and 7; their wait on k.act is for the mean's copy and covers none of these transposes. With banks 4 and 5 the check passed; with bank 7 for the second half it ended in PsumBankConflict between a PE transpose and a DVE subtraction that nothing orders. Bank 4, the loftr gap, the bias load and the attention counts were not isolated. The forecast named a data race; the report names a bank conflict, and its two accesses share no bytes. In these runs, PE writes between mean and center in src/citri/norm.py held in bank 6 alone before the change and in 4, 5 and 6 after it, and failed with bank 7 in place of 5.

Read before the verdict: src/schedule.py:1-80, src/schedule.py:80-159, src/common/sections.py:1-80, src/common/arena.py:1-80, src/dsdec/cache.py:1-55, src/common/norms.py:1-60, src/citri/conv.py:1-75, src/common/stream.py:1-60, src/loftr/mlp.py:1-70.
